# Will this change to a Trainium2 kernel pass its check?

The kernel runs 3 model parts in a row (qwen306, citri, f5) on the 8 cores of one Trainium2 chip. It is written with Tile and Bass and kept as a source tree under src/, which a build step joins into one file. The check builds it, runs it in the instruction-level simulator with the race detector on, and compares the outputs with a reference. The source before the change passes.

## The change

~~~diff
--- a/src/citri/output.py
+++ b/src/citri/output.py
@@ -1,13 +1,12 @@
 from src.citri import plan
 from src.citri.config import D, KD, OWN, T
-from src.common import exchange, turn
+from src.common import turn
 from src.common.base import BF16, P
 def run(ctx):
-    nc, y1 = ctx.nc, ctx.kept["y1T"]
-    whole = ctx.kept["y1_whole"] = nc.dram_tensor("y1_whole", [T, D], BF16)
+    y1 = ctx.kept["y1T"]
     t = ctx.bank("y1_turned", [OWN, KD, P], BF16, 2)
     turn.blocks(ctx, t, [y1[:, k, :] for k in range(KD)])
     mine = ctx.sb("y1_rows", [OWN, KD, P], BF16, plan.NAT)
     turn.evacuate(ctx, False, mine, t)
-    exchange.to_first(ctx, whole[:, :], [(0, OWN, mine.rearrange("t k d -> t (k d)"))])
+    ctx.kept["to_first"].send(ctx.outs[1], [T, D], [(0, OWN, mine.rearrange("t k d -> t (k d)"))])
 
--- a/src/common/exchange.py
+++ b/src/common/exchange.py
@@ -1,5 +1,5 @@
 from concourse.replica_groups import get_cc_xor_peer_info
-from src.common.base import CORES, ENG
+from src.common.base import BF16, CORES, ENG
 ALL = [list(range(CORES))]
 def _send(ctx, recv, send, **pattern):
     with ctx.tc.collective(replica_groups=ALL, shared_outs=[recv], sems=1) as cc:
@@ -10,28 +10,51 @@
     _send(ctx, recv, send, rearrange=pattern)
 def gather(ctx, recv, send, pattern="R p f -> S p R f"):
     _send(ctx, recv, send, repeat=pattern)
-def to_first(ctx, whole, parts):
-    tc = ctx.tc
-    for first, rows, tile in parts:
-        ctx.nc.gpsimd.dma_start(out=whole[first : first + rows, :], in_=tile)
-    with tc.collective(replica_groups=ALL, shared_outs=[whole], sems=1, stream="out") as cc:
-        (sem,) = cc.sems
-        for arm in tc.SwitchCoreId([ENG.Pool]):
+class ToFirst:
+    def __init__(self, ctx):
+        self.ctx, self.sem, self.total, self.pairs = ctx, ctx.tc.alloc_semaphore("rows_arrived", fresh=True), {}, []
+        self.count, self.flag = 0, ctx.tc.alloc_semaphore("rows_flag")
+    def peer(self, arm, rank):
+        return get_cc_xor_peer_info(arm.logical - arm.logical % CORES + rank, rank, node_id_4=arm.node_id_4)
+    def send(self, out, shape, parts):
+        nc, name = self.ctx.nc, f"rows{self.count}"
+        self.count += 1
+        whole, own = (nc.dram_tensor(f"{name}_{n}", shape, BF16) for n in ("whole", "own"))
+        self.pairs.append((out, whole, own, [(first, rows) for first, rows, _ in parts]))
+        for first, rows, tile in parts:
+            nc.sync.dma_start(out=own[first : first + rows, :], in_=tile)
+        for arm in self.ctx.tc.SwitchCoreId([ENG.Pool]):
             rank = arm.logical % CORES
-            to_0 = lambda r: get_cc_xor_peer_info(arm.logical - rank + r, r, node_id_4=arm.node_id_4)
             if rank == 0:
-                cc.wait_entry_barrier(synchronizes=[whole])
-                total = sum(to_0(r).peer_dma_mask.bit_count() for r in range(1, CORES))
-                cc.wait_inc(sem, total * len(parts), acquire=[whole])
+                masks = [self.peer(arm, r).peer_dma_mask for r in range(1, CORES)]
+                self.total[int(arm)] = self.total.get(int(arm), 0) + sum(m.bit_count() for m in masks) * len(parts)
                 continue
-            peer = to_0(rank)
+            peer = self.peer(arm, rank)
             for first, rows, tile in parts:
-                out = whole[first + rows * rank : first + rows * (rank + 1), :]
-                where = dict(pid=peer.peer_pid, routing_id=peer.peer_routing_id, dma_engine_mask=peer.peer_dma_mask)
-                cc.remote_dma(out, tile, remote_sem=sem, **where)
-def store(ctx, pairs):
-    for arm in ctx.tc.SwitchCoreId([ENG.SP]):
-        if arm.logical % CORES == 0:
-            for out, whole in pairs:
-                ctx.nc.sync.dma_start(out=out[:, :], in_=whole[:, :])
+                nc.gpsimd.remote_dma(
+                    whole[first + rows * rank : first + rows * (rank + 1), :],
+                    tile,
+                    remote_sem=self.sem,
+                    local_sem=None,
+                    pid=peer.peer_pid,
+                    routing_id=peer.peer_routing_id,
+                    dma_engine_mask=peer.peer_dma_mask,
+                )
+    def store(self):
+        tc, nc, whole = self.ctx.tc, self.ctx.nc, [pair[1] for pair in self.pairs]
+        with tc.tile_critical(name=f"rows_arrived{self.count}", done={(self.flag, 1): [w[:, :] for w in whole]}):
+            nc.sync.clobber_nop([nc.sync.lower_ap(w[:, :]) for w in whole])
+            for arm in nc.sync.switch_core_id():
+                if arm.logical % CORES == 0:
+                    nc.sync.wait_ge(self.sem, self.total[int(arm)])
+            nc.sync.nop().then_inc(self.flag, 1)
+        for arm in tc.SwitchCoreId([ENG.SP]):
+            if arm.logical % CORES:
+                continue
+            for out, whole, own, parts in self.pairs:
+                for first, rows in parts:
+                    nc.sync.dma_start(out=out[first : first + rows, :], in_=own[first : first + rows, :])
+                    rest = slice(first + rows, first + CORES * rows)
+                    nc.sync.dma_start(out=out[rest, :], in_=whole[rest, :])
+        self.pairs = []
 
--- a/src/f5/ffn.py
+++ b/src/f5/ffn.py
@@ -1,4 +1,4 @@
-from src.common import exchange, pipeline, turn
+from src.common import pipeline, turn
 from src.common.base import ACT, ALU, BF16, F32, P
 from src.common.stream import column_blocks, row_blocks
 from src.f5 import plan
@@ -36,12 +36,10 @@
                 self.ctx.stream.done(f"{name}{j}")
         return gated(self.ctx, "f5_y2", self.out, self.ctx.kept["mod"][5], start, BF16, plan.Y2)
 def output(ctx, y2):
-    nc = ctx.nc
-    whole = nc.dram_tensor("y2_whole", [T, D], BF16)
     t = ctx.bank("y2_turned", [OWN, KD, P], BF16, 1)
     turn.blocks(ctx, t, [y2[:, k, :] for k in range(KD)])
     mine = ctx.sb("y2_rows", [OWN, KD, P], BF16, plan.NAT)
-    nc.vector.tensor_copy(mine, t)
-    exchange.to_first(ctx, whole[:, :], [(0, OWN, mine.rearrange("t k d -> t (k d)"))])
-    exchange.store(ctx, [(ctx.outs[2], whole)])
+    ctx.nc.vector.tensor_copy(mine, t)
+    ctx.kept["to_first"].send(ctx.outs[2], [T, D], [(0, OWN, mine.rearrange("t k d -> t (k d)"))])
+    ctx.kept["to_first"].store()
 
--- a/src/qwen/output.py
+++ b/src/qwen/output.py
@@ -1,16 +1,14 @@
-from src.common import exchange, turn
+from src.common import turn
 from src.common.base import BF16, P
 from src.qwen import plan
 from src.qwen.config import CITRI, D, FRONT, HALO, KD, SPLIT, T
 def run(ctx):
-    nc, y0 = ctx.nc, ctx.kept["y0T"]
-    whole = ctx.kept["y0_whole"] = nc.dram_tensor("y0_whole", [T, D], BF16)
-    parts = []
+    y0, parts = ctx.kept["y0T"], []
     for b, (name, col, n, at, row) in enumerate((("front", 0, FRONT, plan.Y0F, 0), ("citri", FRONT + HALO, CITRI, plan.Y0C, SPLIT))):
         t = ctx.bank(f"y0_{name}_turned", [n, KD, P], BF16, 2 + b)
         turn.blocks(ctx, t, [y0[:, k, col : col + n] for k in range(KD)])
         mine = ctx.sb(f"y0_{name}", [n, KD, P], BF16, at)
         turn.evacuate(ctx, b == 0, mine, t)
         parts.append((row, n, mine.rearrange("t k d -> t (k d)")))
-    exchange.to_first(ctx, whole[:, :], parts)
+    ctx.kept["to_first"].send(ctx.outs[0], [T, D], parts)
 
--- a/src/schedule.py
+++ b/src/schedule.py
@@ -24,6 +24,7 @@
     arena.close()
 def start(ctx):
     kept = ctx.kept
+    kept["to_first"] = exchange.ToFirst(ctx)
     load.start(ctx)
     consts.build(ctx)
     act.use(ctx, act.EXP)
@@ -66,6 +67,6 @@
     send = f5_attention.Attention(ctx).run()
     recv = ctx.sb("f5_mix_recv", [P, 8, 64], BF16, fplan.MIXR)
     exchange.scatter(ctx, recv, send.rearrange("p (s t) -> p s t", s=8))
-    exchange.store(ctx, [(ctx.outs[0], kept["y0_whole"]), (ctx.outs[1], kept["y1_whole"])])
+    kept["to_first"].store()
     f5_ffn.output(ctx, f5_ffn.Ffn(ctx, *f5_oproj.run(ctx, recv, base)).run())
 
~~~

## Review

The change replaces exchange.to_first and exchange.store by a ToFirst class with bare remote_dma and a fresh semaphore. How does src/schedule.py order start, the outputs and the last steps, and where would ToFirst be created?

~~~text
$ cat -n src/schedule.py | sed -n '1,75p'
1	from src.citri import blocks, taps
2	from src.citri import ffn as citri_ffn
3	from src.citri import output as y1_output
4	from src.common import act, consts, exchange
5	from src.common.arena import RING_SLOTS, Arena
6	from src.common.base import P, BF16, Ctx
7	from src.common.pipeline import merge, spread
8	from src.common.stream import Stream
9	from src.f5 import attention as f5_attention
10	from src.f5 import enter, mod, prepare
11	from src.f5 import ffn as f5_ffn
12	from src.f5 import oproj as f5_oproj
13	from src.f5 import plan as fplan
14	from src.qwen import attention, load, mlp, oproj, output, qkv
15	def run(tc, ins, outs):
16	    arena = Arena(tc)
17	    ctx = Ctx(tc, ins, outs, arena)
18	    ctx.stream = Stream(ctx)
19	    with tc.manual_schedule():
20	        start(ctx)
21	        qwen(ctx)
22	        citri(ctx)
23	        f5(ctx)
24	    arena.close()
25	def start(ctx):
26	    kept = ctx.kept
27	    load.start(ctx)
28	    consts.build(ctx)
29	    act.use(ctx, act.EXP)
30	    ctx.stream.add(mod.loads(ctx) + oproj.loads(ctx) + mlp.loads(ctx))
31	    ctx.stream.add(citri_ffn.loads(ctx, 0) + prepare.loads(ctx) + citri_ffn.loads(ctx, 1))
32	    ctx.stream.add(f5_oproj.loads(ctx) + f5_ffn.loads(ctx))
33	    for b in range(2):
34	        taps.load(ctx, b)
35	    mod.load(ctx)
36	    ctx.stream.start(8)
37	    kept["vec"].turn(7)
38	    load.gain_rows(ctx)
39	    load.tables(ctx, ctx.nc.gpsimd, slice(4, 8))
40	    consts.flags(ctx)
41	def qwen(ctx):
42	    heads = qkv.Qkv(ctx)
43	    vectors = [lambda: taps.vectors(ctx, 0), lambda: taps.vectors(ctx, 1), lambda: mod.vectors(ctx), lambda: mod.condition(ctx)]
44	    heads.run(spread(vectors, 7))
45	    qkv.keep_own(ctx)
46	    ctx.stream.start(RING_SLOTS)
47	    build = taps.matrices(ctx, 0) + taps.matrices(ctx, 1)
48	    mixes = attention.Attention(ctx).run(merge({3: [lambda: mod.run(ctx)]}, spread(build, 0, each=5)))
49	    prepare.load(ctx)
50	    oproj.run(ctx, mixes)
51	    mlp.Mlp(ctx).run({8: [lambda: prepare.widen(ctx)], 10: [lambda: mod.columns(ctx)]}, {0: [lambda: prepare.tables(ctx)]})
52	def citri(ctx):
53	    def first_wait():
54	        output.run(ctx)
55	        taps.biases(ctx, 1)
56	        prepare.weights(ctx)
57	        taps.gains(ctx, 1)
58	    blocks.first(ctx, ctx.kept["y0T"][:, :6, 48:], first_wait)
59	    blocks.second(ctx, lambda: prepare.up_bias(ctx))
60	def f5(ctx):
61	    kept = ctx.kept
62	    enter.run(ctx)
63	    y1_output.run(ctx)
64	    enter.residual(ctx)
65	    base = f5_oproj.gate_base(ctx, "f5_x1", kept["mod"][2], kept["f5_xr"], kept["f5"]["b_o"])
66	    send = f5_attention.Attention(ctx).run()
67	    recv = ctx.sb("f5_mix_recv", [P, 8, 64], BF16, fplan.MIXR)
68	    exchange.scatter(ctx, recv, send.rearrange("p (s t) -> p s t", s=8))
69	    exchange.store(ctx, [(ctx.outs[0], kept["y0_whole"]), (ctx.outs[1], kept["y1_whole"])])
70	    f5_ffn.output(ctx, f5_ffn.Ffn(ctx, *f5_oproj.run(ctx, recv, base)).run())
~~~

The change creates ToFirst first in start; the lines show outputs y0, y1 and y2 in that order, a scatter at line 68 between y1 and the first store. Hazards: early y2 increments meeting the first wait, tile reuse at NAT without a send wait, an unready semaphore, unordered arrivals, a Pool or SP block. Where does lib/concourse define remote_dma, fresh, clobber_nop and tile_critical?

~~~text
$ grep -rnE 'def remote_dma|fresh|def clobber_nop|def tile_critical|def alloc_semaphore|local_sem is None|local_sem:' lib/concourse
(library or docs, not printed)
~~~

The grep pointed to lib/concourse/tile_rust.pyi, with alloc_semaphore at line 734 and tile_critical at line 849. What does alloc_semaphore with fresh promise about the value of an id at the start and about clears before remote increments?

~~~text
$ cat -n lib/concourse/tile_rust.pyi | sed -n '725,765p'
(library or docs, not printed)
~~~

What does the done argument of tile_critical declare, and how are the accesses and waits inside such a block ordered against other Tile instructions?

~~~text
$ cat -n lib/concourse/tile_rust.pyi | sed -n '849,925p'
(library or docs, not printed)
~~~

Lines 734 to 747 show that a fresh id avoids ids cleared while the context is open, and is meant for a semaphore that other cores increment and whose first increments no local step can place behind such a clear; tile_critical's stub did not explain done. What do docs say about bare remote_dma, local_sem, done, and several increments or waits on one remote semaphore?

~~~text
$ grep -rnE 'remote_dma|local_sem|remote_sem|done=|semaphore race|clobber_nop|lower_ap' docs
(library or docs, not printed)
~~~

The docs grep pointed to docs/trainium-docs/programming-models/02-tile.md lines 86 to 180. It showed done values count from section entry and that clobber_nop names a write that no operand shows; local_sem=None was not explained. What do lines 118 to 180 say of sections with done, remote signals and the order of other cores' transfers?

~~~text
$ cat -n docs/trainium-docs/programming-models/02-tile.md | sed -n '118,184p'
(library or docs, not printed)
~~~

Lines 118 to 180 show that, for a section with done, Tile makes code behind the section wait for the value of a listed tile where it depends on what the section does with that tile, and item 7 there leaves it to the kernel to order other cores' increments by a handshake in the body, as these are not held back until an earlier section's count is reached. Open are y2 increments reaching the first wait, and NAT reuse while a send reads. Which src lines hold exchanges, remote transfers, NAT placements, handshakes and SP transfers?

~~~text
$ grep -rnE 'exchange\.|remote_|NAT\b|Y0F|Y0C|handshake|collective|wait_ge|wait_inc|nc\.sync|tile_critical|alloc_semaphore|ENG\.SP|to_first' src
src/citri/squeeze.py:19:    exchange.gather(ctx, every, mine, "R p f -> S (R p) f")
src/citri/output.py:10:    mine = ctx.sb("y1_rows", [OWN, KD, P], BF16, plan.NAT)
src/citri/output.py:12:    exchange.to_first(ctx, whole[:, :], [(0, OWN, mine.rearrange("t k d -> t (k d)"))])
src/citri/plan.py:16:NAT = SMALL + 512
src/citri/taps.py:10:    nc.sync.dma_start(out=w_sq, in_=ins[f"citri_w_sq{b}"][:, :].rearrange("(k p) n -> p k n", p=P))
src/citri/taps.py:12:    nc.sync.dma_start(out=w_ex[:SQ, :], in_=ins[f"citri_w_ex{b}"][:, :])
src/citri/taps.py:13:    nc.sync.dma_start(out=w_ex[SQ:, :], in_=ins[f"citri_b_ex{b}"][:].unsqueeze(0))
src/citri/taps.py:15:    nc.sync.dma_start(out=b_sq, in_=ins[f"citri_b_sq{b}"][:].unsqueeze(1))
src/qwen/output.py:9:    for b, (name, col, n, at, row) in enumerate((("front", 0, FRONT, plan.Y0F, 0), ("citri", FRONT + HALO, CITRI, plan.Y0C, SPLIT))):
src/qwen/output.py:15:    exchange.to_first(ctx, whole[:, :], parts)
src/qwen/plan.py:28:Y0F = GATE
src/qwen/plan.py:29:Y0C = GATE + 2048
src/qwen/attention.py:66:            exchange.scatter(self.ctx, self.recv[h], send)
src/qwen/load.py:7:    ctx.nc.sync.dma_start(out=tile, in_=ctx.ins["qwen306_x"][P * i : P * i + P, :])
src/qwen/load.py:23:        nc.sync.dma_start(out=raw[:, i], in_=ins[f"qwen306_{name}"][:, :].rearrange("(i p) d -> p i d", p=P))
src/qwen/load.py:25:        nc.sync.dma_start(out=gains[:, i, :], in_=ins[f"qwen306_g_{name}"][:].partition_broadcast(P))
src/schedule.py:68:    exchange.scatter(ctx, recv, send.rearrange("p (s t) -> p s t", s=8))
src/schedule.py:69:    exchange.store(ctx, [(ctx.outs[0], kept["y0_whole"]), (ctx.outs[1], kept["y1_whole"])])
src/common/stream.py:15:                self.ctx.nc.sync.dma_start(out=tile if cols is None else tile[:, :, cols], in_=src)
src/common/vectors.py:16:            ctx.nc.sync.dma_start(out=self.rows[first : first + count, :], in_=src)
src/common/exchange.py:5:    with ctx.tc.collective(replica_groups=ALL, shared_outs=[recv], sems=1) as cc:
src/common/exchange.py:7:        inc = cc.remote_dma_broadcast_einops(recv, send, remote_sem=sem, **pattern)
src/common/exchange.py:8:        cc.wait_inc(sem, inc, acquire=[recv])
src/common/exchange.py:13:def to_first(ctx, whole, parts):
src/common/exchange.py:17:    with tc.collective(replica_groups=ALL, shared_outs=[whole], sems=1, stream="out") as cc:
src/common/exchange.py:25:                cc.wait_inc(sem, total * len(parts), acquire=[whole])
src/common/exchange.py:31:                cc.remote_dma(out, tile, remote_sem=sem, **where)
src/common/exchange.py:33:    for arm in ctx.tc.SwitchCoreId([ENG.SP]):
src/common/exchange.py:36:                ctx.nc.sync.dma_start(out=out[:, :], in_=whole[:, :])
src/f5/plan.py:30:NAT = T1 + 2048
src/f5/plan.py:31:RSTD = NAT + 2048
src/f5/mod.py:37:    exchange.gather(ctx, every, mine)
src/f5/enter.py:19:    exchange.gather(ctx, every, n, "R p k t -> S p k (R t)")
src/f5/enter.py:21:    exchange.gather(ctx, y1, ctx.kept["y1T"], "R p k t -> S p k (R t)")
src/f5/ffn.py:43:    mine = ctx.sb("y2_rows", [OWN, KD, P], BF16, plan.NAT)
src/f5/ffn.py:45:    exchange.to_first(ctx, whole[:, :], [(0, OWN, mine.rearrange("t k d -> t (k d)"))])
src/f5/ffn.py:46:    exchange.store(ctx, [(ctx.outs[2], whole)])
src/f5/prepare.py:9:        nc.sync.dma_start(out=raw, in_=ctx.ins[f"f5_{name}"][:, :].rearrange("(i p) d -> p i d", p=P))
~~~

The docs lines leave open what a bare remote_dma with local_sem=None does for the tile that it reads. Which lines of lib/concourse define that argument?

~~~text
$ grep -rnE 'def remote_dma\b|def remote_dma\(|local_sem=None|`local_sem|local_sem`|``local_sem' lib/concourse
(library or docs, not printed)
~~~

The src list has no exchange between schedule.py line 68 and the y2 send other than the store at line 69, so nothing printed makes y2 increments wait for core 0's first store. lib/concourse/kernels/custom_comms/mesh.py line 100 says of that kernel's own transfers, made in a collective, that Tile fills in their local signal; it does not speak of a bare remote_dma. What rule does the race detector's stub give for increments concurrent with a wait?

~~~text
$ grep -rnE '[Ss]emaphore race|SemaphoreRace|sem_race|concurrent (with|increment)|different increments|(not|un)ordered.*(increment|semaphore)|increment.*(race|not ordered|unordered)' lib/concourse
(library or docs, not printed)
~~~

The earlier lib list pointed to lib/concourse/bass_core_rust.pyi line 242 for the bare remote_dma. Does its docstring say that local_sem=None leaves the release of the source tile to Tile, and in which order its local and remote increments fall?

~~~text
$ cat -n lib/concourse/bass_core_rust.pyi | sed -n '240,300p'
(library or docs, not printed)
~~~

The stub gives local_sem no meaning and no order between local and remote increments; lib/concourse/race_detector.pyi line 42 names SemaphoreRace. What do its first 80 lines say of when a wait met by several increments is reported?

~~~text
$ cat -n lib/concourse/race_detector.pyi | sed -n '1,80p'
(library or docs, not printed)
~~~

Still open is whether any step after schedule.py line 69 makes another core wait for core 0's SP. Which lines of src/f5 place memory, start the stream and use Pool, so that the path from scatter to y2 send can be judged?

~~~text
$ grep -rnE 'def |fplan\.|plan\.|stream\.|import|gpsimd|ENG\.Pool' src/f5
src/f5/plan.py:1:from src.common.arena import WORK
src/f5/mod.py:1:from src.common import exchange
src/f5/mod.py:2:from src.common.base import ACT, ALU, BF16, F32, P
src/f5/mod.py:3:from src.common.stream import row_blocks
src/f5/mod.py:4:from src.common.vectors import Columns
src/f5/mod.py:5:from src.f5 import plan
src/f5/mod.py:6:from src.f5.config import KD
src/f5/mod.py:8:def load(ctx):
src/f5/mod.py:9:    ctx.kept["f5_cols"] = Columns(ctx, "f5", [f"f5_{n}" for n in NAMES], plan.ROWS)
src/f5/mod.py:10:def vectors(ctx):
src/f5/mod.py:14:def loads(ctx):
src/f5/mod.py:16:def condition(ctx):
src/f5/mod.py:24:def run(ctx):
src/f5/mod.py:27:    w = [ctx.stream.take(f"mod{j}") for j in range(2)]
src/f5/mod.py:33:        ctx.stream.done(f"mod{j}")
src/f5/mod.py:38:def columns(ctx):
src/f5/enter.py:1:from src.citri import conv
src/f5/enter.py:2:from src.citri.config import OWN
src/f5/enter.py:3:from src.citri.config import T as T1
src/f5/enter.py:4:from src.common import exchange
src/f5/enter.py:5:from src.common.base import ALU, BF16, P, ds
src/f5/enter.py:6:from src.f5 import plan
src/f5/enter.py:7:from src.f5.config import KD, KN
src/f5/enter.py:8:def normed(ctx):
src/f5/enter.py:13:    n = ctx.sb("f5_n", [P, KN, OWN], BF16, plan.N1)
src/f5/enter.py:16:def run(ctx):
src/f5/enter.py:18:    every = ctx.sb("n_all", [P, KN, T1], BF16, plan.NG)
src/f5/enter.py:20:    y1 = ctx.sb("y1_all", [P, KN, T1], BF16, plan.Y1G)
src/f5/enter.py:23:def residual(ctx):
src/f5/enter.py:24:    xr = ctx.sb("f5_xr", [P, KD, 64], BF16, plan.XR)
src/f5/enter.py:26:    ctx.nc.gpsimd.tensor_copy(xr[:, :KN, :], ctx.kept["y1_all"][:, :, mine])
src/f5/enter.py:27:    ctx.nc.gpsimd.tensor_copy(xr[:, KN:, :], ctx.kept["y1_all"][:, : KD - KN, mine])
src/f5/attention.py:1:from src.common import pipeline, softmax, turn
src/f5/attention.py:2:from src.common.base import ACT, ALU, BF16, F32, P
src/f5/attention.py:3:from src.f5 import plan
src/f5/attention.py:4:from src.f5.config import HD, KN, SCALE, T, TT
src/f5/attention.py:5:def project(ctx):
src/f5/attention.py:13:        q = ctx.sb(f"f5_q{i}", [P, T], BF16, plan.QK + 1024 * i)
src/f5/attention.py:17:        a, b = (ctx.sb(f"f5_rope{x}{i}", [P, T], BF16, plan.TMP + 1024 * j) for j, x in enumerate("ab"))
src/f5/attention.py:20:        r = ctx.sb(f"f5_r{i}", [P, T], BF16, plan.QR + 1024 * i)
(116 lines in all)
~~~

The stub names SemaphoreRace without its rule, and the shown src/f5 lines did not give the rest of the path to the y2 send or prove that path free of a wait for core 0's SP. Which outcome does the check give?

## Verdict

1. The change replaces three collectives, each asking for one semaphore slot and with an entry barrier wait on rank 0 (old exchange.py lines 17 to 25), by bare remote_dma sends that all increment one rows_arrived semaphore.
2. Start value: tile_rust.pyi lines 742 to 745 say a fresh id is not one cleared while the context is open, for a semaphore that other cores increment and whose first increments no local step can place behind such a clear. This start-up risk is likely closed.
3. Reuse of the NAT tiles after a send: mesh.py line 100 says that Tile fills in the local signal of that kernel's own transfers in a collective. Likely covered here too, but it stays open.
4. Deadlock: core 0's SP waits for y0 and y1, whose sends stand before the scatter of schedule.py line 68 in program order. A cycle is unlikely, though not fully read.
5. Main risk: the first store, at line 69, waits for the y0 plus y1 total. The y2 sends at line 70 increment the same semaphore. The grep over src shows exchange calls in schedule.py, squeeze, mod, enter, qwen attention and the output files; the scatter at line 68 is the last before y2. After it, another core needs nothing seen from core 0's SP.
6. A fast core's y2 increments can thus likely stand in for a slow core's y1 increments. For sections with done, item 7 of 02-tile.md leaves the order of other cores' increments to the kernel, by a handshake in the body, and the change adds no handshake. The detector likely reports this wait.

Forecast: semaphore race.

## The check

~~~text
tile_stack_qwen306_citri_f5.py: 37 modules, 1317 lines
E   concourse.bass_interp.WorkerRaceCondition: Worker process crashed during simulation: 1 (exit code 1)
E   Worker 1 raised bass_rust.SemaphoreRace: core 2 (I-6314) increments semaphore 101:rows_arrived from 240 to 256 and is ordered neither after SP (I-4907)'s wait for it >= 240 nor after core 6 (I-2726) (incremented it to 8), core 6 (I-2727) (incremented it to 16), core 7 (I-2728) (incremented it to 24), core 7 (I-2729) (incremented it to 32), core 1 (I-2734) (incremented it to 48), core 1 (I-2735) (incremented it to 64), core 4 (I-2730) (incremented it to 72), core 4 (I-2731) (incremented it to 80), core 3 (I-2738) (incremented it to 96), core 3 (I-2739) (incremented it to 112), core 5 (I-2732) (incremented it to 120), core 5 (I-2733) (incremented it to 128), core 2 (I-2736) (incremented it to 144), core 2 (I-2737) (incremented it to 160), core 1 (I-4240) (incremented it to 176), core 3 (I-4242) (incremented it to 192), core 2 (I-4241) (incremented it to 208), core 4 (I-4238) (incremented it to 216), core 7 (I-4237) (incremented it to 224), core 5 (I-4239) (incremented it to 232), core 6 (I-4236) (incremented it to 240), which that wait counted: on hardware it may land first and be 
1 failed
~~~

## Finding the cause

The check names core 2's increment of rows_arrived from 240 to 256, ordered neither after SP's wait for at least 240 nor after the increments that the wait counted. Which lines of src/common/exchange.py now allocate that semaphore, add to the totals and wait?

~~~text
$ cat -n src/common/exchange.py | sed -n '1,62p'
1	from concourse.replica_groups import get_cc_xor_peer_info
2	from src.common.base import BF16, CORES, ENG
3	ALL = [list(range(CORES))]
4	def _send(ctx, recv, send, **pattern):
5	    with ctx.tc.collective(replica_groups=ALL, shared_outs=[recv], sems=1) as cc:
6	        (sem,) = cc.sems
7	        inc = cc.remote_dma_broadcast_einops(recv, send, remote_sem=sem, **pattern)
8	        cc.wait_inc(sem, inc, acquire=[recv])
9	def scatter(ctx, recv, send, pattern="R p S f -> S p R f"):
10	    _send(ctx, recv, send, rearrange=pattern)
11	def gather(ctx, recv, send, pattern="R p f -> S p R f"):
12	    _send(ctx, recv, send, repeat=pattern)
13	class ToFirst:
14	    def __init__(self, ctx):
15	        self.ctx, self.sem, self.total, self.pairs = ctx, ctx.tc.alloc_semaphore("rows_arrived", fresh=True), {}, []
16	        self.count, self.flag = 0, ctx.tc.alloc_semaphore("rows_flag")
17	    def peer(self, arm, rank):
18	        return get_cc_xor_peer_info(arm.logical - arm.logical % CORES + rank, rank, node_id_4=arm.node_id_4)
19	    def send(self, out, shape, parts):
20	        nc, name = self.ctx.nc, f"rows{self.count}"
21	        self.count += 1
22	        whole, own = (nc.dram_tensor(f"{name}_{n}", shape, BF16) for n in ("whole", "own"))
23	        self.pairs.append((out, whole, own, [(first, rows) for first, rows, _ in parts]))
24	        for first, rows, tile in parts:
25	            nc.sync.dma_start(out=own[first : first + rows, :], in_=tile)
26	        for arm in self.ctx.tc.SwitchCoreId([ENG.Pool]):
27	            rank = arm.logical % CORES
28	            if rank == 0:
29	                masks = [self.peer(arm, r).peer_dma_mask for r in range(1, CORES)]
30	                self.total[int(arm)] = self.total.get(int(arm), 0) + sum(m.bit_count() for m in masks) * len(parts)
31	                continue
32	            peer = self.peer(arm, rank)
33	            for first, rows, tile in parts:
34	                nc.gpsimd.remote_dma(
35	                    whole[first + rows * rank : first + rows * (rank + 1), :],
36	                    tile,
37	                    remote_sem=self.sem,
38	                    local_sem=None,
39	                    pid=peer.peer_pid,
40	                    routing_id=peer.peer_routing_id,
41	                    dma_engine_mask=peer.peer_dma_mask,
42	                )
43	    def store(self):
44	        tc, nc, whole = self.ctx.tc, self.ctx.nc, [pair[1] for pair in self.pairs]
45	        with tc.tile_critical(name=f"rows_arrived{self.count}", done={(self.flag, 1): [w[:, :] for w in whole]}):
46	            nc.sync.clobber_nop([nc.sync.lower_ap(w[:, :]) for w in whole])
47	            for arm in nc.sync.switch_core_id():
48	                if arm.logical % CORES == 0:
49	                    nc.sync.wait_ge(self.sem, self.total[int(arm)])
50	            nc.sync.nop().then_inc(self.flag, 1)
51	        for arm in tc.SwitchCoreId([ENG.SP]):
52	            if arm.logical % CORES:
53	                continue
54	            for out, whole, own, parts in self.pairs:
55	                for first, rows in parts:
56	                    nc.sync.dma_start(out=out[first : first + rows, :], in_=own[first : first + rows, :])
57	                    rest = slice(first + rows, first + CORES * rows)
58	                    nc.sync.dma_start(out=out[rest, :], in_=whole[rest, :])
59	        self.pairs = []
~~~

The message gives core 2's instruction as I-6314 and SP's wait as I-4907. Does check.log say more about these two instructions, such as the source lines that issued them?

~~~text
$ grep -rnE 'I-6314|I-4907|exchange\.py|rows_arrived|fresh' check.log
31:bass_rust.SemaphoreRace: core 2 (I-6314) increments semaphore 101:rows_arrived from 240 to 256 and is ordered neither after SP (I-4907)'s wait for it >= 240 nor after core 6 (I-2726) (incremented it to 8), core 6 (I-2727) (incremented it to 16), core 7 (I-2728) (incremented it to 24), core 7 (I-2729) (incremented it
46:E   Worker 1 raised bass_rust.SemaphoreRace: core 2 (I-6314) increments semaphore 101:rows_arrived from 240 to 256 and is ordered neither after SP (I-4907)'s wait for it >= 240 nor after core 6 (I-2726) (incremented it to 8), core 6 (I-2727) (incremented it to 16), core 7 (I-2728) (incremented it to 24), core 7 (I-2
~~~

The lines printed from check.log give the same message and, as far as they go, no source line for either instruction; exchange.py line 15 allocates one semaphore, line 30 adds to a running total, line 37 increments it and line 49 waits on it. Does one semaphore per store cure the reported race?

The message names core 2's I-6314, which raises rows_arrived from 240 to 256, and SP's wait for at least 240. The wait counts 160 from the y0 increments listed up to core 2's I-2737 and 80 more from the seven y1 increments up to 240. I-6314 is likely core 2's y2 send. schedule.py calls store for y0 and y1 before f5_ffn.output, and exchange.py line 49 then waits on the semaphore that line 15 allocates once for all three outputs and line 37 increments. No order holds core 2's y2 send behind core 0's wait or behind the other cores' y1 arrivals, so on hardware it could complete the 240 while a y1 block is missing. The old code gave each to_first its own collective.

~~~diff
--- a/src/common/exchange.py
+++ b/src/common/exchange.py
@@ -12,7 +12,8 @@
     _send(ctx, recv, send, repeat=pattern)
 class ToFirst:
     def __init__(self, ctx):
-        self.ctx, self.sem, self.total, self.pairs = ctx, ctx.tc.alloc_semaphore("rows_arrived", fresh=True), {}, []
+        self.ctx, self.total, self.pairs, self.batch = ctx, {}, [], 0
+        self.sems = [ctx.tc.alloc_semaphore(f"rows_arrived_{n}", fresh=True) for n in range(2)]
         self.count, self.flag = 0, ctx.tc.alloc_semaphore("rows_flag")
     def peer(self, arm, rank):
         return get_cc_xor_peer_info(arm.logical - arm.logical % CORES + rank, rank, node_id_4=arm.node_id_4)
@@ -34,7 +35,7 @@
                 nc.gpsimd.remote_dma(
                     whole[first + rows * rank : first + rows * (rank + 1), :],
                     tile,
-                    remote_sem=self.sem,
+                    remote_sem=self.sems[self.batch],
                     local_sem=None,
                     pid=peer.peer_pid,
                     routing_id=peer.peer_routing_id,
@@ -46,7 +47,7 @@
             nc.sync.clobber_nop([nc.sync.lower_ap(w[:, :]) for w in whole])
             for arm in nc.sync.switch_core_id():
                 if arm.logical % CORES == 0:
-                    nc.sync.wait_ge(self.sem, self.total[int(arm)])
+                    nc.sync.wait_ge(self.sems[self.batch], self.total[int(arm)])
             nc.sync.nop().then_inc(self.flag, 1)
         for arm in tc.SwitchCoreId([ENG.SP]):
             if arm.logical % CORES:
@@ -56,5 +57,5 @@
                     nc.sync.dma_start(out=out[first : first + rows, :], in_=own[first : first + rows, :])
                     rest = slice(first + rows, first + CORES * rows)
                     nc.sync.dma_start(out=out[rest, :], in_=whole[rest, :])
-        self.pairs = []
+        self.pairs, self.total, self.batch = [], {}, self.batch + 1
 
~~~

The check likely passes. The first wait counts y0 and y1 on the first semaphore, and y2 counts from zero on the second, so no increment of y2 can meet the first wait. A second fault hidden behind the reported race, such as one in the reuse of a sent tile, is possible but less likely.

~~~text
tile_stack_qwen306_citri_f5.py: 37 modules, 1318 lines
Relative error of output 0 in the simulator: 2.938e-03
Relative error of output 1 in the simulator: 3.540e-03
Relative error of output 2 in the simulator: 4.477e-03
1 passed
~~~

The fix was run again with one part left out at a time (lines of the changed kernel):
- src/common/exchange.py:15: needed; without it: E   AttributeError: 'common_exchange__ToFirst' object has no attribute 'sems'. Did you mean: 'sem'?
- src/common/exchange.py:37: needed; without it: E   AttributeError: 'common_exchange__ToFirst' object has no attribute 'sem'. Did you mean: 'sems'?
- src/common/exchange.py:49: needed; without it: E   AttributeError: 'common_exchange__ToFirst' object has no attribute 'sem'. Did you mean: 'sems'?
- src/common/exchange.py:59: needed; without it: E   concourse.bass_interp.WorkerRaceCondition: Worker process crashed during simulation: 1 (exit code 1)

## Why

In src/common/exchange.py, ToFirst allocated one semaphore, rows_arrived, for the sends of all three outputs, and the first store made core 0's SP wait for 240, the y0 and y1 increments. The first run raised SemaphoreRace: core 2's I-6314, likely its y2 send, raised the count from 240 to 256, ordered neither after that wait nor after the increments it counted. With a semaphore and total per store the check passed. Without the fix's part at line 59, which moves to the next semaphore and resets the total, WorkerRaceCondition returned; its printed line names no semaphore, and the two were not tried apart.

In these runs, one semaphore across two stores failed where a later send was ordered neither after the first wait nor after the arrivals it counted, while a collective per output, or a semaphore per store, passed.

Read before the verdict: src/schedule.py:1-75, lib/concourse/tile_rust.pyi:725-765, lib/concourse/tile_rust.pyi:849-925, docs/trainium-docs/programming-models/02-tile.md:118-184, lib/concourse/bass_core_rust.pyi:240-300, lib/concourse/race_detector.pyi:1-80.
